# Will this change to a Trainium2 kernel pass its check?

The kernel runs 3 model parts in a row (beit, qwen317, starcoder3) on the 8 cores of one Trainium2 chip. It is written with Tile and Bass and kept as a source tree under src/, which a build step joins into one file. The check builds it, runs it in the instruction-level simulator with the race detector on, and compares the outputs with a reference. The source before the change passes.

## The change

~~~diff
--- a/src/qwen317/attention.py
+++ b/src/qwen317/attention.py
@@ -4,6 +4,7 @@
 from src.common.matmul import accumulate, flip
 from src.common.softmax import peak, weigh
 from src.common.stream import landed
+from src.common.warm import warm
 from src.qwen317.plan import part
 def score(k, at, m, turned):
     nc, s, t = k.nc, k.s, k.t
@@ -31,7 +32,7 @@
             last = nc.tensor.transpose(bank[:, i:i + 128], t.qp[:, 2 * m + e, r * 128:r * 128 + 128], t.ident[:])
     last.then_inc(s.pn, 1)
     by_act(k, t.qpts[:, m, :256 * b], bank[:, :256 * b], (s.pn, n + 1), s.fn[n % 4])
-    nc.tensor.wait_ge(s.fn[(n + 1) % 4], (n + 1) // 4)
+    warm(k, n + 1, 3)
     nc.tensor.wait_ge(s.fn[n % 4], n // 4 + 1)
     for e in range(2):
         for r in range(b):
--- a/src/schedule.py
+++ b/src/schedule.py
@@ -132,22 +132,25 @@
     at = q_qkv.product(k, at, 0, 8)
     at = q_qkv.rotate(k, at, 0)
     at = b_mlp.down(k, at, 1, 3, turned, 2)
-    n = at.n
-    at = q_qkv.turn(k, at, 0)
-    at = q_attn.score(k, at, 0, n)
-    at = q_qkv.product(k, at, 1, 8)
-    at = q_qkv.rotate(k, at, 1)
-    at = q_attn.mix(k, at, 0, u)
-    for eng in (nc.scalar, nc.vector):
-        for x in (5, 6):
-            eng.wait_ge(s.sent[x], 16)
-    at = q_attn.project(k, at, 0, at.n - 1, 10)
-    n = at.n
-    at = q_qkv.turn(k, at, 1)
-    at = q_attn.score(k, at, 1, n)
-    warm(k, at.n, 3)
-    at = q_attn.mix(k, at, 1, u + 2)
-    at = q_attn.project(k, at, 1, at.n - 1, 11)
+    warm(k, at.n, 4)
+    for m in range(2):
+        n = at.n
+        if m == 1:
+            at = q_qkv.product(k, at, 1, 8)
+            at = q_qkv.rotate(k, at, 1)
+            warm(k, at.n, 8)
+            n = at.n
+        at = q_qkv.turn(k, at, m)
+        warm(k, at.n, 3)
+        at = q_attn.score(k, at, m, n)
+        warm(k, at.n, 6)
+        at = q_attn.mix(k, at, m, u + 2 * m)
+        warm(k, at.n, 2)
+        if m == 0:
+            for eng in (nc.scalar, nc.vector):
+                for x in (5, 6):
+                    eng.wait_ge(s.sent[x], 16)
+        at = q_attn.project(k, at, m, at.n - 1, 10 + m)
     done, n = (s.pw, 2 * at.w), at.n
     at = b_mlp.up(k, at, 2, 4)
     at = q_tok.enter_sum(k, at, 0, 10)
~~~

## Review

The change moves product and rotate of half 1 behind project of half 0 in src/schedule.py and replaces a wait in src/qwen317/attention.py with a warm call. What does src/qwen317/attention.py hold around score, mix and project, and which semaphores and banks do they use?

~~~text
$ cat -n src/qwen317/attention.py | sed -n '1,80p'
1	from src.common import exchange
2	from src.common.arena import narrow, narrow16, wide
3	from src.common.evac import by_act, by_dve
4	from src.common.matmul import accumulate, flip
5	from src.common.softmax import peak, weigh
6	from src.common.stream import landed
7	from src.qwen317.plan import part
8	def score(k, at, m, turned):
9	    nc, s, t = k.nc, k.s, k.t
10	    wd = (m + 1) * 128
11	    nc.tensor.wait_ge(s.fn[turned % 4], turned // 4 + 1)
12	    nc.tensor.wait_ge(s.cp, 6)
13	    for e in range(2):
14	        w = at.w + e
15	        nc.tensor.wait_ge(s.fw[w % 2], 2 * (w // 2))
16	        nc.tensor.matmul(wide(k, w)[:, :wd], t.qkt[:, e, m * 128:wd], t.qkt[:, 2, :wd], start=True, stop=False)
17	        nc.tensor.matmul(wide(k, w)[:, m * 128:wd], t.ident[:], t.mask[:], start=False, stop=True).then_inc(s.pw, 2)
18	    for e in range(2):
19	        peak(k, at.soft + e, at.w + e, wd, t.qp[:, 2 * m + e, :wd])
20	    for e in range(2):
21	        weigh(k, at.soft + e, at.w + e, t.qp[:, 2 * m + e, :wd])
22	    return at._replace(w=at.w + 2, soft=at.soft + 2)
23	def mix(k, at, m, u):
24	    nc, s, t, n, b = k.nc, k.s, k.t, at.n, m + 1
25	    bank = narrow16(k, n)
26	    nc.tensor.wait_ge(s.fn[n % 4], n // 4)
27	    nc.tensor.wait_ge(s.sp, u + 2)
28	    for e in range(2):
29	        for r in range(b):
30	            i = (e * b + r) * 128
31	            last = nc.tensor.transpose(bank[:, i:i + 128], t.qp[:, 2 * m + e, r * 128:r * 128 + 128], t.ident[:])
32	    last.then_inc(s.pn, 1)
33	    by_act(k, t.qpts[:, m, :256 * b], bank[:, :256 * b], (s.pn, n + 1), s.fn[n % 4])
34	    nc.tensor.wait_ge(s.fn[(n + 1) % 4], (n + 1) // 4)
35	    nc.tensor.wait_ge(s.fn[n % 4], n // 4 + 1)
36	    for e in range(2):
37	        for r in range(b):
38	            i = (e * b + r) * 128
39	            last = nc.tensor.matmul(narrow(k, n + 1)[:, e * 128:e * 128 + 128], t.qval[:, r, :], t.qpts[:, m, i:i + 128], start=r == 0, stop=r == m)
40	    last.then_inc(s.pn, 1)
41	    by_act(k, t.qmix[:, m, :], narrow(k, n + 1)[:, :256], (s.pn, n + 2), s.fn[(n + 1) % 4])
42	    return at._replace(n=n + 2)
43	def project(k, at, m, mixed, x):
44	    nc, s, t = k.nc, k.s, k.t
45	    landed(k, nc.tensor, "qo_w")
46	    nc.tensor.wait_ge(s.fn[mixed % 4], mixed // 4 + 1)
47	    for i in range(2):
48	        w = at.w + i
49	        nc.tensor.wait_ge(s.fw[w % 2], 2 * (w // 2))
50	        for h in range(2):
51	            cols, half = slice(1024 * i + 512 * h, 1024 * i + 512 * h + 512), slice(512 * h, 512 * h + 512)
52	            accumulate(k, wide(k, w)[:, half], lambda e: t.qmix[:, m, e * 128:e * 128 + 128], lambda e: t.qo_w[:, e, cols], 2).then_inc(s.pw, 1)
53	            (by_act if h else by_dve)(k, part(k, m)[:, cols], wide(k, w)[:, half], (s.pw, 2 * w + 1 + h), s.fw[w % 2])
54	    send(k, x, m, (at.w, at.w + 1))
55	    return at._replace(w=at.w + 2)
56	def send(k, x, m, ends):
57	    for w in ends:
58	        k.nc.gpsimd.wait_ge(k.s.fw[w % 2], 2 * (w // 2) + 2)
59	    exchange.scatter(k, x, k.t.qgot[:, m:m + 1, :], part(k, m)[:].unsqueeze(1))
~~~

The change calls warm, imported from src.common.warm, in several new places, and its body is not yet printed. In mix, line 34 waited on fn before the write of bank n+1. Does warm itself wait on fn, and which bank does it write?

~~~text
$ cat -n src/common/warm.py | sed -n '1,40p'
1	from src.common.arena import narrow
2	def warm(k, n, count):
3	    nc, s = k.nc, k.s
4	    nc.tensor.wait_ge(s.fn[n % 4], n // 4)
5	    for _ in range(count):
6	        nc.tensor.matmul(narrow(k, n), k.t.ident[:], k.t.zeros[:], start=True, stop=True)
~~~

The whole order of the schedule matters to the moved calls, since product and rotate for half 1 now follow mix and project of half 0. The changed block of src/schedule.py begins at line 132. What follows the block, and which later waits use the counts that the block leaves behind?

~~~text
$ cat -n src/schedule.py | sed -n '126,205p'
126	    n = at.n
127	    at = b_mlp.turn(k, at, i, made)
128	    return b_mlp.down(k, at, m, i, n, sent)
129	def qwen_attention(k, at, turned):
130	    nc, s, t = k.nc, k.s, k.t
131	    u, before = at.soft, at.n - 1
132	    at = q_qkv.product(k, at, 0, 8)
133	    at = q_qkv.rotate(k, at, 0)
134	    at = b_mlp.down(k, at, 1, 3, turned, 2)
135	    n = at.n
136	    at = q_qkv.turn(k, at, 0)
137	    at = q_attn.score(k, at, 0, n)
138	    at = q_qkv.product(k, at, 1, 8)
139	    at = q_qkv.rotate(k, at, 1)
140	    at = q_attn.mix(k, at, 0, u)
141	    for eng in (nc.scalar, nc.vector):
142	        for x in (5, 6):
143	            eng.wait_ge(s.sent[x], 16)
144	    at = q_attn.project(k, at, 0, at.n - 1, 10)
145	    n = at.n
146	    at = q_qkv.turn(k, at, 1)
147	    at = q_attn.score(k, at, 1, n)
148	    warm(k, at.n, 3)
149	    at = q_attn.mix(k, at, 1, u + 2)
150	    at = q_attn.project(k, at, 1, at.n - 1, 11)
151	    done, n = (s.pw, 2 * at.w), at.n
152	    at = b_mlp.up(k, at, 2, 4)
153	    at = q_tok.enter_sum(k, at, 0, 10)
154	    warm(k, at.n, 2)
155	    at = q_tok.enter_finish(k, at, 0, 13)
156	    b_mlp.activate(k, 4, n, before)
157	    at = mlp_down(k, at, 2, 4, n, 2)
158	    b_mlp.send(k, 12, (0, 1, 2), [at.w - 1])
159	    norm.table(k)
160	    at = q_tok.enter_sum(k, at, 1, 11)
161	    warm(k, at.n, 2)
162	    at = q_tok.enter_finish(k, at, 1, 14)
163	    at = b_mlp.leave(k, at, (12,), (0, 1, 2))
164	    at = rows(k, at, t.by[:], t.brows[:], (s.nd, at.dve), (by_act, by_act))
165	    return at, done, (at.n - 2, at.n - 1)
166	def qwen_mlp(k, at, attention_done, y0):
167	    nc, s, t = k.nc, k.s, k.t
168	    nc.sync.wait_ge(*attention_done)
169	    stream.issue(k, qwen.loads(k, 4, (s.got[14], 16)))
170	    stream.issue(k, star.loads(k, 0, ()))
171	    stream.issue(k, star.loads(k, 1, ()))
172	    nc.gpsimd.wait_ge(s.got[14], 16)
173	    publish(k, 19, k.y[0], t.brows[:], y0)
174	    ups = []
175	    for m in range(2):
176	        w = at.w
177	        for i in range(2):
178	            for h in range(2):
179	                q_mlp.block(k, w + i, w, m, i, h, 13 + m)
180	        at = at._replace(w=w + 2)
181	        ups.append(w + 1)
182	    for part in (2, 3):
183	        stream.issue(k, star.loads(k, part, ((s.pw, 2 * at.w), (s.got[18], 16))))
184	    nc.gpsimd.wait_ge(s.sent[12], 16)
185	    for m in range(2):
186	        at = q_mlp.down(k, at, m, ups[m], 10 + m)
187	        q_attn.send(k, 15 + m, m, (at.w - 2, at.w - 1))
188	    nc.gpsimd.wait_ge(s.pw, 2 * at.w)
189	    exchange.grant(k, 1)
190	    norm.table(k)
191	    for m in range(2):
192	        warm(k, at.n, 5)
193	        n = at.n
194	        at = s_tok.arrive_sum(k, q_tok.leave(k, at, m, 15 + m), m, n)
195	        warm(k, at.n, 3)
196	        at = s_tok.arrive_center(k, at, m)
197	        warm(k, at.n, 3)
198	        at = s_tok.arrive_finish(k, at, m, 17 + m)
199	    at = rows(k, at, t.qy[:], t.qrows[:32, :2048], (s.fn[n % 4], n // 4 + 1), (by_act, by_act))
200	    for n in (at.n - 4, at.n - 3):
201	        nc.scalar.wait_ge(s.fn[n % 4], n // 4 + 1)
202	    nc.scalar.copy(t.qrows[:32, 2048:], t.qrows[:32, :1024]).then_inc(s.res2, 1)
203	    return at, range(at.n - 4, at.n)
204	def publish(k, x, y, out, ends):
205	    for n in ends:
~~~

The mix and score code reads qp, qkt, qval, qpts and mask tiles. Where is the q_qkv module, and which files of src define turn, product and rotate?

~~~text
$ grep -rnE 'def (turn|product|rotate|peak|weigh|by_act|by_dve|narrow|narrow16|wide|scatter|flip|accumulate|part|landed|down|up)\(' src
src/starcoder3/mlp.py:18:def turn(k, at, m, made):
src/starcoder3/mlp.py:24:def down(k, at, m, i, turned, x):
src/qwen317/mlp.py:26:def down(k, at, m, made, sent):
src/qwen317/plan.py:50:def part(k, m):
src/qwen317/qkv.py:5:def product(k, at, m, x):
src/qwen317/qkv.py:15:def rotate(k, at, m):
src/qwen317/qkv.py:37:def turn(k, at, m):
src/common/arena.py:22:def wide(k, w):
src/common/arena.py:24:def narrow(k, n):
src/common/arena.py:27:def narrow16(k, n):
src/common/stream.py:14:def landed(k, eng, *names):
src/common/evac.py:1:def by_act(k, out, bank, full, free):
src/common/evac.py:4:def by_dve(k, out, bank, full, free):
src/common/vectors.py:11:def wide(v, c):
src/common/matmul.py:2:def accumulate(k, out, left, right, n, row=None, first=0):
src/common/matmul.py:12:def flip(k, n, rows, count):
src/common/exchange.py:1:def scatter(k, x, out, in_):
src/common/softmax.py:3:def peak(k, u, w, width, p):
src/common/softmax.py:11:def weigh(k, u, w, p):
src/beit/mlp.py:27:def up(k, at, m, x):
src/beit/mlp.py:40:def turn(k, at, i, made):
src/beit/mlp.py:46:def down(k, at, m, i, turned, sent):
src/beit/ln.py:24:def turn(k, m, n):
src/beit/attention.py:25:def turn(k, n, u, e):
src/beit/qkv.py:59:def product(k, m, n, turned, bias):
~~~

src/common/warm.py line 4 waits on fn[n % 4] for n // 4, as old mix line 34 did for n+1, and line 6 writes narrow(k, n) from ident and zeros. How do product, rotate and turn in src/qwen317/qkv.py wait and count?

~~~text
$ cat -n src/qwen317/qkv.py | sed -n '1,60p'
1	from src.common.arena import narrow16, wide
2	from src.common.evac import by_act
3	from src.common.matmul import accumulate, flip
4	from src.common.types import AF, OP
5	def product(k, at, m, x):
6	    nc, s, t, w = k.nc, k.s, k.t, at.w
7	    nc.tensor.wait_ge(s.got[x], 16)
8	    nc.tensor.wait_ge(s.gd, 8)
9	    nc.tensor.wait_ge(s.fw[w % 2], 2 * (w // 2))
10	    accumulate(k, wide(k, w)[:, :512], lambda j: t.qz[:, m * 128:m * 128 + 128, j], lambda j: t.qqkv_w[:, j, :], 8).then_inc(s.pw, 2)
11	    nc.scalar.wait_ge(s.pw, 2 * w + 2)
12	    nc.scalar.copy(t.qn[:, m].rearrange("t h d -> t (h d)"), wide(k, w)[:, :384]).then_inc(s.ra, 1)
13	    nc.scalar.copy(t.qval[:, m, :], wide(k, w)[:, 384:512]).then_inc(s.fw[w % 2], 2)
14	    return at._replace(w=w + 1)
15	def rotate(k, at, m):
16	    nc, s, t = k.nc, k.s, k.t
17	    qk, v, sw, ms, rd, ra = t.qn[:, m], t.qv[:, m], t.qsw[:, m], t.qms[:, m], 3 * m, 4 * m + 1
18	    nc.scalar.wait_ge(s.ra, ra)
19	    for h in range(3):
20	        last = nc.scalar.activation(t.qjunk[:, m, h], qk[:, h], AF.Square, accum_out=ms[:, h:h + 1])
21	    last.then_inc(s.ra, 1)
22	    nc.scalar.wait_ge(s.ra, ra + 1)
23	    nc.scalar.activation(ms, ms, AF.Ln, bias=t.eps[:, 0:1], scale=1.0 / 128).then_inc(s.ra, 1)
24	    nc.scalar.wait_ge(s.ra, ra + 2)
25	    nc.scalar.activation(ms, ms, AF.Exp, scale=-0.5).then_inc(s.ra, 1)
26	    nc.vector.wait_ge(s.ra, ra)
27	    nc.vector.wait_ge(s.cd, 14)
28	    nc.vector.tensor_tensor(sw[:, :, :64], qk[:, :, 64:], t.qsg[:, m, :, :64], op=OP.mult)
29	    nc.vector.tensor_tensor(sw[:, :, 64:], qk[:, :, :64], t.qsg[:, m, :, 64:], op=OP.mult)
30	    nc.vector.tensor_tensor(v, qk, t.qcg[:, m], op=OP.mult).then_inc(s.rd, 1)
31	    nc.vector.wait_ge(s.rd, rd + 1)
32	    nc.vector.tensor_tensor(v, v, sw, op=OP.add).then_inc(s.rd, 1)
33	    nc.vector.wait_ge(s.rd, rd + 2)
34	    nc.vector.wait_ge(s.ra, ra + 3)
35	    nc.vector.tensor_tensor(t.qrot[:, m, :].rearrange("t (h d) -> t h d", h=3), v, ms.unsqueeze(2).to_broadcast([128, 3, 128]), op=OP.mult).then_inc(s.rd, 1)
36	    return at
37	def turn(k, at, m):
38	    n = at.n
39	    k.nc.tensor.wait_ge(k.s.rd, 3 * m + 3)
40	    flip(k, n, k.t.qrot[:, m, :], 3)
41	    by_act(k, k.t.qkt[:, :, m * 128:m * 128 + 128], narrow16(k, n)[:, :384].rearrange("p (h q) -> p h q", h=3), (k.s.pn, n + 1), k.s.fn[n % 4])
42	    return at._replace(n=n + 1)
~~~

The block ends with project, whose send calls exchange.scatter on slot 10 or 11, and Act and DVE wait on sent[5] and sent[6] first. What does src/common/exchange.py do with sent, got and credit?

~~~text
$ cat -n src/common/exchange.py | sed -n '1,50p'
1	def scatter(k, x, out, in_):
2	    return k.nc.gpsimd.remote_dma_broadcast_einops(
3	        out, in_, remote_sem=k.s.got[x], local_sem=k.s.sent[x], rearrange="R (S p) m f -> S (R p) m f", sizes={"p": 16})
4	def gather(k, x, out, in_):
5	    return k.nc.gpsimd.remote_dma_broadcast_einops(
6	        out, in_, remote_sem=k.s.got[x], local_sem=k.s.sent[x], repeat="R p m f -> S p m R f")
7	def gather_rows(k, x, out, in_):
8	    return k.nc.gpsimd.remote_dma_broadcast_einops(
9	        out, in_, remote_sem=k.s.got[x], local_sem=k.s.sent[x], repeat="R (m p) f -> S m R p f", sizes={"p": 16})
10	def gather_tokens(k, x, out, in_):
11	    return k.nc.gpsimd.remote_dma_broadcast_einops(
12	        out, in_, remote_sem=k.s.got[x], local_sem=k.s.sent[x], repeat="R p f -> S (R p) f")
13	def grant(k, c):
14	    return k.nc.gpsimd.remote_sem_update_broadcast(remote_sem=k.s.credit[c], local_sem=k.s.credit_sent[c])
~~~

The grep placed part in src/qwen317/plan.py at line 50, and project 0 writes it after Act and DVE wait on sent[5] and sent[6]. What is part, where are the Qwen tiles placed and who shares their bytes?

~~~text
$ cat -n src/qwen317/plan.py | sed -n '1,75p'
1	from src.common import arena
2	from src.common.arena import stack
3	from src.common.stream import by_features, by_rows
4	from src.common.types import BF, F32
5	VECTORS = ("qwen317_g_a", "qwen317_g_m", "starcoder3_g_m", "starcoder3_b_m")
6	STARTS = (0, 16, 32, 56, 80)
7	A = arena.ACTS
8	ROWS = [
9	    *stack(4_096, 0, 9, ("qvec", [128, 80], BF), ("qvecf", [128, 80], F32), ("qms", [128, 2, 3], F32), ("qy", [128, 32, 16], BF)),
10	    *stack(arena.QWEN_W, 0, 3, ("qqkv_w", [128, 16, 512], BF), ("qo_w", [128, 2, 2048], BF)),
11	    *stack(arena.QWEN_W + 24_576, 0, 5, ("qgu_w", [128, 2, 16, 768], BF)),
12	    *stack(arena.QWEN_W + 73_728, 4, 5, ("qdown_w", [128, 6, 2048], BF)),
13	    *stack(arena.QWEN_W + 73_728, 2, 3, ("qn", [128, 2, 3, 128], F32), ("qsw", [128, 2, 3, 128], F32), ("qrot", [128, 2, 384], BF),
14	           ("qjunk", [128, 2, 3, 128], BF), ("qv", [128, 2, 3, 128], F32), ("qkt", [128, 3, 256], BF), ("qval", [128, 2, 128], BF),
15	           ("qp", [128, 4, 256], BF), ("qpts", [128, 2, 512], BF), ("qmix", [128, 2, 256], BF)),
16	    *stack(A + 62_720, 0, 3, ("qcg", [128, 2, 3, 128], F32), ("qsg", [128, 2, 3, 128], F32), ("qcs", [128, 2, 2, 64], BF), ("qg", [128, 2, 128], BF)),
17	    *stack(A + 62_720, 5, 9, ("qrows", [33, 3072], BF)),
18	    *stack(A + 42_752, 2, 3, ("qz", [128, 256, 8], BF)),
19	    *stack(A + 42_752, 4, 5, ("qhall", [128, 256, 16], BF)),
20	    *stack(A + 50_944, 2, 5, ("qhs", [128, 32, 16], BF), ("qzs", [128, 32, 8], BF)),
21	    *stack(A + 52_480, 2, 6, ("qx", [128, 32, 16], F32)),
22	    *stack(A + 16_384, 3, 6, ("qgot", [128, 2, 2048], BF)),
23	    *stack(A + 30_720, 3, 6, ("qpart0", [128, 2048], BF)),
24	    *stack(A + 6_144, 3, 6, ("qpart1", [128, 2048], BF)),
25	    *stack(arena.BEIT_W, 5, 5, ("qact", [128, 2, 768], F32), ("qhr", [128, 2, 768], BF), ("qhidt", [128, 2, 768], BF)),
26	]
27	def loads(k, part, gate=None):
28	    ins, t = k.ins, k.t
29	    half = lambda i, n, h: by_features(t.qgu_w[:, i, 8 * h:8 * h + 8, :], ins[f"qwen317_w_{n}"], h)
30	    if part == 0:
31	        for n, a, b in (("q", 0, 256), ("k", 256, 384), ("v", 384, 512)):
32	            w = ins[f"qwen317_w_{n}"].rearrange("(h p j) n -> h p j n", p=128, j=8)
33	            yield f"qw{n}", [(t.qqkv_w[:, 8 * h:8 * h + 8, a:b], w[h]) for h in range(2)], gate
34	    elif part == 1:
35	        yield "qo_w", by_rows(t.qo_w, ins["qwen317_w_o"], 1024), gate
36	        yield "qwgate", half(0, "gate", 0) + half(0, "gate", 1), gate
37	    elif part < 4:
38	        yield f"qwup{part - 2}", half(1, "up", part - 2), gate
39	    else:
40	        yield "qdown", by_rows(t.qdown_w, ins["qwen317_w_down"], 1024), gate
41	def small(k, eng):
42	    ins, t, sem = k.ins, k.t, k.s.vec2
43	    for i, n in enumerate(("cos", "sin")):
44	        eng.dma_start(t.qcs[:, i], ins[f"qwen317_{n}"].rearrange("(m t) d -> t m d", t=128)).then_inc(sem, 16)
45	    for i, n in enumerate(("g_qn", "g_kn")):
46	        eng.dma_start(t.qg[:, i], ins[f"qwen317_{n}"][:].unsqueeze(0).to_broadcast([128, 128])).then_inc(sem, 16)
47	def vec(k, name):
48	    i = VECTORS.index(name)
49	    return k.t.qvecf[:, STARTS[i]:STARTS[i + 1]]
50	def part(k, m):
51	    return (k.t.qpart0, k.t.qpart1)[m]
~~~

In plan.py line 18 qz lies at A+42752 with life 2 to 3 and line 19 places qhall there too. Product 1 reads qz and now follows project 0 with its send on 10. Where over src are qz and qhall written and read?

~~~text
$ grep -rnE 'qz\b|qhall|"qzs"|qzs\b|qhs\b' src
src/qwen317/tokens.py:7:    at = norm.rms_finish(k, at, y, None, 1024, 0, t.qzs[:])
src/qwen317/tokens.py:9:    exchange.gather(k, x, spread(t.qz[:]), t.qzs[:].rearrange("p (m t) c -> p m (t c)", t=16))
src/qwen317/tokens.py:25:    at = norm.rms_finish(k, at, t.qx[:, own, :], vec(k, "qwen317_g_m"), 2048, 0, t.qhs[:, own, :])
src/qwen317/tokens.py:27:    exchange.gather(k, x, spread(t.qhall[:])[:, m:m + 1], t.qhs[:, own, :].rearrange("p (m t) c -> p m (t c)", t=16))
src/qwen317/mlp.py:14:    left, right = lambda j: t.qhall[:, m * 128:m * 128 + 128, j], lambda j: t.qgu_w[:, i, j, cols]
src/qwen317/plan.py:18:    *stack(A + 42_752, 2, 3, ("qz", [128, 256, 8], BF)),
src/qwen317/plan.py:19:    *stack(A + 42_752, 4, 5, ("qhall", [128, 256, 16], BF)),
src/qwen317/plan.py:20:    *stack(A + 50_944, 2, 5, ("qhs", [128, 32, 16], BF), ("qzs", [128, 32, 8], BF)),
src/qwen317/qkv.py:10:    accumulate(k, wide(k, w)[:, :512], lambda j: t.qz[:, m * 128:m * 128 + 128, j], lambda j: t.qqkv_w[:, j, :], 8).then_inc(s.pw, 2)
~~~

The grep showed qz filled at src/qwen317/tokens.py line 9, read at src/qwen317/qkv.py line 10, and qhall filled from line 27 of tokens.py. What does a core wait on between its project 0 and gather 13?

~~~text
$ cat -n src/qwen317/tokens.py | sed -n '1,45p'
1	from src.common import exchange, norm
2	from src.common.matmul import fold
3	from src.common.types import OP
4	from src.qwen317.plan import vec
5	def arrive(k, at, x, y):
6	    nc, s, t = k.nc, k.s, k.t
7	    at = norm.rms_finish(k, at, y, None, 1024, 0, t.qzs[:])
8	    nc.gpsimd.wait_ge(s.nd, at.dve)
9	    exchange.gather(k, x, spread(t.qz[:]), t.qzs[:].rearrange("p (m t) c -> p m (t c)", t=16))
10	    nc.vector.tensor_copy(t.qx[:].rearrange("p t (h j) -> p t h j", h=2), y.unsqueeze(2).to_broadcast([128, 32, 2, 8])).then_inc(s.nd, 1)
11	    return at._replace(dve=at.dve + 1)
12	def enter_sum(k, at, m, x):
13	    nc, s, t, n = k.nc, k.s, k.t, at.n
14	    own = slice(16 * m, 16 * m + 16)
15	    nc.tensor.wait_ge(s.got[x], 16)
16	    sums = fold(k, n, [t.qgot[:, m, :]], 16)
17	    nc.vector.wait_ge(s.nd, at.dve)
18	    nc.vector.wait_ge(s.pn, n + 1)
19	    nc.vector.tensor_tensor(t.qx[:, own, :], t.qx[:, own, :], sums, op=OP.add).then_inc(s.fn[n % 4], 1)
20	    nc.vector.wait_ge(s.fn[n % 4], n // 4 + 1)
21	    return norm.rms_sum(k, at._replace(n=n + 1), t.qx[:, own, :])
22	def enter_finish(k, at, m, x):
23	    nc, s, t = k.nc, k.s, k.t
24	    own = slice(16 * m, 16 * m + 16)
25	    at = norm.rms_finish(k, at, t.qx[:, own, :], vec(k, "qwen317_g_m"), 2048, 0, t.qhs[:, own, :])
26	    nc.gpsimd.wait_ge(s.nd, at.dve)
27	    exchange.gather(k, x, spread(t.qhall[:])[:, m:m + 1], t.qhs[:, own, :].rearrange("p (m t) c -> p m (t c)", t=16))
28	    return at
29	def leave(k, at, m, x_in):
30	    nc, s, t, n = k.nc, k.s, k.t, at.n
31	    own = slice(16 * m, 16 * m + 16)
32	    nc.tensor.wait_ge(s.got[x_in], 16)
33	    sums = fold(k, n, [t.qgot[:, m, :]], 16)
34	    nc.vector.wait_ge(s.pn, n + 1)
35	    nc.vector.tensor_tensor(t.qy[:, own, :], t.qx[:, own, :], sums, op=OP.add).then_inc(s.fn[n % 4], 1)
36	    nc.vector.wait_ge(s.fn[n % 4], n // 4 + 1)
37	    return at._replace(n=n + 1)
38	def spread(hall):
39	    return hall.rearrange("p (m r t) c -> p m r (t c)", r=8, t=16)
~~~

Of enter_sum, rms_sum and rms_finish, the latter two sit in the common norm module, and the fold over the got tile is in the matmul module. What does src/common/matmul.py hold, including flip and the fn wait of fold?

~~~text
$ grep -rnE . src/common/matmul.py
1:from src.common.arena import narrow, narrow16
2:def accumulate(k, out, left, right, n, row=None, first=0):
3:    nc = k.nc
4:    for j in range(first, n):
5:        last = nc.tensor.matmul(out, left(j), right(j), start=j == 0, stop=j == n - 1 and row is None)
6:    if row is not None:
7:        last = nc.tensor.matmul(out, k.t.one[:], row, start=False, stop=True)
8:    return last
9:def accumulate_begin(k, out, left, right, n):
10:    for j in range(n):
11:        k.nc.tensor.matmul(out, left(j), right(j), start=j == 0, stop=False)
12:def flip(k, n, rows, count):
13:    nc, s = k.nc, k.s
14:    bank = narrow16(k, n)
15:    nc.tensor.wait_ge(s.fn[n % 4], n // 4)
16:    for i in range(count):
17:        last = nc.tensor.transpose(bank[:, i * 128:i * 128 + 128], rows[:, i * 128:i * 128 + 128], k.t.ident[:])
18:    last.then_inc(s.pn, 1)
19:def fold(k, n, parts, chunks):
20:    nc, s = k.nc, k.s
21:    sums = narrow(k, n)[:, :16 * len(parts) * chunks].rearrange("p (t c) -> p t c", c=chunks)
22:    nc.tensor.wait_ge(s.fn[n % 4], n // 4)
23:    for i, part in enumerate(parts):
24:        for c in range(chunks):
25:            h, j = divmod(c, 8)
26:            last = nc.tensor.matmul(sums[:, 16 * i:16 * i + 16, c], part[:, h * 1024 + j:h * 1024 + 1024:8], k.t.sel[:], start=True, stop=True)
27:    last.then_inc(s.pn, 1)
28:    return sums
~~~

tokens.py calls norm.rms_sum and norm.rms_finish, from src/common/norm.py, between fold and gather 13. Do those functions wait on anything that another core sets?

~~~text
$ cat -n src/common/norm.py | sed -n '1,60p'
1	from src.common.arena import narrow
2	from src.common.types import AF, AX, OP
3	from src.common.vectors import long, wide
4	def table(k):
5	    k.nc.scalar.preload_act_table_set("natural_log_exp_and_others")
6	def block(tile, t, c):
7	    return tile[:, :t * c].rearrange("p (t c) -> p t c", c=c)
8	def across(k, n, step, t):
9	    nc, s = k.nc, k.s
10	    nc.tensor.wait_ge(s.fn[n % 4], n // 4)
11	    nc.tensor.wait_ge(s.nd, step)
12	    nc.tensor.matmul(narrow(k, n)[:, :t], k.t.ones[:], k.t.nsum[:, :t], start=True, stop=True).then_inc(s.pn, 1)
13	def rstd(k, at, n, t, d, eps):
14	    nc, s = k.nc, k.s
15	    r = k.t.nrstd[:, :t]
16	    nc.scalar.wait_ge(s.pn, n + 1)
17	    nc.scalar.activation(r, narrow(k, n)[:, :t], AF.Ln, bias=k.t.eps[:, eps:eps + 1], scale=1.0 / d).then_inc(s.fn[n % 4], 1)
18	    nc.scalar.wait_ge(s.fn[n % 4], n // 4 + 1)
19	    nc.scalar.activation(r, r, AF.Exp, scale=-0.5).then_inc(s.na, 1)
20	def ln_sum(k, at, x):
21	    nc, s = k.nc, k.s
22	    nc.vector.wait_ge(s.nd, at.dve)
23	    nc.vector.tensor_reduce(k.t.nsum[:, :x.shape[1]], x, axis=AX.X, op=OP.add).then_inc(s.nd, 1)
24	    return at._replace(dve=at.dve + 1)
25	def ln_center(k, at, x, d):
26	    nc, s, n, q = k.nc, k.s, at.n, at.dve
27	    _, t, c = x.shape
28	    cent, sq = block(k.t.nx, t, c), block(k.t.nsq, t, c)
29	    across(k, n, q, t)
30	    nc.vector.wait_ge(s.pn, n + 1)
31	    nc.vector.scalar_tensor_tensor(cent, wide(narrow(k, n)[:, :t], c), -1.0 / d, x, op0=OP.mult, op1=OP.add).then_inc(s.fn[n % 4], 1)
32	    nc.vector.wait_ge(s.fn[n % 4], n // 4 + 1)
33	    nc.vector.tensor_tensor(sq, cent, cent, op=OP.mult).then_inc(s.nd, 1)
34	    nc.vector.wait_ge(s.nd, q + 1)
35	    nc.vector.tensor_reduce(k.t.nsum[:, :t], sq, axis=AX.X, op=OP.add).then_inc(s.nd, 1)
36	    return at._replace(n=n + 1, dve=q + 2)
37	def ln_finish(k, at, g, b, d, eps, out):
38	    nc, s, n, q = k.nc, k.s, at.n, at.dve
39	    _, t, c = out.shape
40	    cent, sq = block(k.t.nx, t, c), block(k.t.nsq, t, c)
41	    across(k, n, q, t)
42	    nc.vector.wait_ge(s.nd, q)
43	    nc.vector.tensor_tensor(sq, cent, long(g, t), op=OP.mult).then_inc(s.nd, 1)
44	    rstd(k, at, n, t, d, eps)
45	    nc.vector.wait_ge(s.na, at.norm + 1)
46	    nc.vector.wait_ge(s.nd, q + 1)
47	    nc.vector.tensor_tensor(sq, sq, wide(k.t.nrstd[:, :t], c), op=OP.mult).then_inc(s.nd, 1)
48	    nc.vector.wait_ge(s.nd, q + 2)
49	    nc.vector.tensor_tensor(out, sq, long(b, t), op=OP.add).then_inc(s.nd, 1)
50	    return at._replace(n=n + 1, norm=at.norm + 1, dve=q + 3)
51	def rms_sum(k, at, x):
52	    nc, s, q = k.nc, k.s, at.dve
53	    _, t, c = x.shape
54	    sq = block(k.t.nsq, t, c)
55	    nc.vector.wait_ge(s.nd, q)
56	    nc.vector.tensor_tensor(sq, x, x, op=OP.mult).then_inc(s.nd, 1)
57	    nc.vector.wait_ge(s.nd, q + 1)
58	    nc.vector.tensor_reduce(k.t.nsum[:, :t], sq, axis=AX.X, op=OP.add).then_inc(s.nd, 1)
59	    return at._replace(dve=q + 2)
60	def rms_finish(k, at, x, g, d, eps, out):
~~~

norm.py lines 51 to 59 name local counts. Does rms_finish, from line 60, wait on another core?

~~~text
$ cat -n src/common/norm.py | sed -n '60,80p'
60	def rms_finish(k, at, x, g, d, eps, out):
61	    nc, s, n, q = k.nc, k.s, at.n, at.dve
62	    _, t, c = x.shape
63	    across(k, n, q, t)
64	    if g is not None:
65	        xg = block(k.t.nx, t, c)
66	        nc.vector.tensor_tensor(xg, x, long(g, t), op=OP.mult).then_inc(s.nd, 1)
67	        x, q = xg, q + 1
68	    rstd(k, at, n, t, d, eps)
69	    nc.vector.wait_ge(s.na, at.norm + 1)
70	    nc.vector.wait_ge(s.nd, q)
71	    nc.vector.tensor_tensor(out, x, wide(k.t.nrstd[:, :t], c), op=OP.mult).then_inc(s.nd, 1)
72	    return at._replace(n=n + 1, norm=at.norm + 1, dve=q + 1)
~~~

norm.py lines 60 to 72 wait on fn, nd, na and pn, with no got among them. Nothing read orders gather 13 of one core after product 1 of another. Does the check report a race on the bytes shared by qz and qhall?

## Verdict

1. The change moves product 1, which reads qz (src/qwen317/qkv.py line 10), from before mix 0 to after project 0 and its send on 10.
2. qz (256*8*2 = 4096 bytes) and qhall both begin at A+42752 (src/qwen317/plan.py lines 18 and 19). Gather 13 writes qhall half 0, 128*16*2 = 4096 bytes, so it covers qz, including the half that product 1 reads.
3. Before, product 1 preceded project 0 on the tensor engine. send waits on fw (attention.py line 58), so got[10] covered every core's qz reads, and gather 13 follows got[10] (tokens.py lines 15 to 27).
4. Now send 10 precedes product 1. Between got[10] and gather 13, tokens.py lines 16 to 26 and norm.py lines 8 to 19 and 51 to 72 wait on nd, pn, fn and na, set locally. The got[11] wait comes later (schedule.py line 160). A fast core may overwrite qz on a slow one.
5. warm keeps mix's fn wait (warm.py line 4) and adds no increment: closed.
6. Counts: product 1 takes the w after project 0's two, and their fw waits at qkv.py line 9 and attention.py line 49 follow: closed. The sent waits still precede project 0.
7. Open: the detector's rule. Data race weighs most.

Forecast: data race.

## The check

~~~text
tile_stack_beit_qwen317_starcoder3.py: 33 modules, 1300 lines
E   concourse.bass_interp.WorkerRaceCondition: Worker process crashed during simulation: 1 (exit code 1), 2 (exit code 1), 3 (exit code 1), 4 (exit code 1), 5 (exit code 1), 6 (exit code 1), 7 (exit code 1), 8 (exit code 1)
E   Worker 1 raised bass_rust.RaceCondition: Multi-core race on timed_kernel/qhall_168: prior op issued by core 0, current op issued by core 7 (detected on core 0)
E   WRITE(timed_kernel/qhall_168) without proper synchronization with prior op READ(timed_kernel/qz_167) which is core 0 PE instruction #522, but this WRITE is only synchronized with core 0 PE instructions through #521.
E   Prior Instruction I-1695 :  PE Matmult wait:S[fw1]>=18 out=[dt.float32@psum_set+1024:[[4096, 128], [1, 512]]] in=[dt.bfloat16@timed_kernel/qqkv_w_148_set:[[8192, 128], [1, 512]], dt.bfloat16@timed_kernel/qz_167_set+1024:[[2048, 128], [8, 128]]] start_tensor_calc=True stop_tensor_calc=False tile_size=(128, 128) tile_position=(0, 0)  layer=timed_kernel
E   Current Instruction I-1883 :  PL RemoteDMABroadcastHostgenTriggerAnt wait:S[nd]>=25 out=[dt.bfloat16@timed_kernel/qhall_168_set:[[4096, 128], [1, 2048]]] in=[dt.bfloat16@timed_kernel/qhs_169_set:[[512, 128], [1, 256]]] contiguous_bytes=512 remote_sem=153 remote_sem_name=got13 local_sem_update=SyncUpdate(sync_type='semaphore', id=197, ant_name='sent13', update_mode='sem-add-imm', update_value=16, update_reg=None) src_stride_d=0 src_stride_i=262144 src_stride_j=0 dst_stride_s=512 dst_stride_i=262144 dst_stride_j=0 dim_i=128 dim_j=1 dst_shared=False cce=0 cce_dtype=0 replica_group_size=8 port_peer_only=False  layer=timed_kernel
E   Prior READ AP: PhysicalAccessPattern(ap=[[2048, 128], [8, 128]], offset=1024, dtype=dt.bfloat16, dynamic_ap_info=None, memref='timed_kernel/qz_167', memsetref='timed_kernel/qz_167_set', shape_register=None, bass_ap=None)
E   Current WRITE AP: PhysicalAccessPattern(ap=[[4096, 128], [1, 256]], offset=1792, dtype=dt.bfloat16, dynamic_ap_info=None, memref='timed_kernel/qhall_168', memsetref='timed_kernel/qhall_168_set', shape_register=None, bass_ap=None)
E   Shadow view of prior READ:871
E   Shadow view of current WRITE:995
E   Prior Instruction Traceback:
E     File "test_sim_stack_beit_qwen317_starcoder3.py", line 1161, in test_tile_stack_beit_qwen317_starcoder3
E       _rtest()
E     File "test_sim_stack_beit_qwen317_starcoder3.py", line 867, in test_tile_stack_beit_qwen317_starcoder3
E       _ret = tile_stack_beit_qwen317_starcoder3_kernel(tc, ins, outs)
E     File "src/main.py:14, in tile_stack_beit_qwen317_starcoder3_kernel
E       schedule__run(tc, ins, outs)
E     File "src/schedule.py:27, in schedule__run
E       at, attention_done, y0 = schedule__qwen_attention(k, at, turned)
E     File "src/schedule.py:139, in schedule__qwen_attention
E       at = qwen317_qkv__product(k, at, 1, 8)
E     File "src/qwen317/qkv.py:10, in qwen317_qkv__product
E       common_matmul__accumulate(k, common_arena__wide(k, w)[:, :512], lambda j: t.qz[:, m * 128:m * 128 + 128, j], lambda j: t.qqkv_w[:, j, :], 8).then_inc(s.pw, 2)
E     File "src/common/matmul.py:5, in common_matmul__accumulate
E       last = nc.tensor.matmul(out, left(j), right(j), start=j == 0, stop=j == n - 1 and row is None)
E   Current Instruction Traceback:
E     File "test_sim_stack_beit_qwen317_starcoder3.py", line 1161, in test_tile_stack_beit_qwen317_starcoder3
E       _rtest()
E     File "test_sim_stack_beit_qwen317_starcoder3.py", line 867, in test_tile_stack_beit_qwen317_starcoder3
E       _ret = tile_stack_beit_qwen317_starcoder3_kernel(tc, ins, outs)
E     File "src/main.py:14, in tile_stack_beit_qwen317_starcoder3_kernel
E       schedule__run(tc, ins, outs)
E     File "src/schedule.py:27, in schedule__run
E       at, attention_done, y0 = schedule__qwen_attention(k, at, turned)
E     File "src/schedule.py:158, in schedule__qwen_attention
E       at = qwen317_tokens__enter_finish(k, at, 0, 13)
E     File "src/qwen317/tokens.py:27, in qwen317_tokens__enter_finish
E       common_exchange__gather(k, x, qwen317_tokens__spread(t.qhall[:])[:, m:m + 1], t.qhs[:, own, :].rearrange("p (m t) c -> p m (t c)", t=16))
E     File "src/common/exchange.py:5, in common_exchange__gather
E       return k.nc.gpsimd.remote_dma_broadcast_einops(
E     File "concourse/bass.py", line 830, in remote_dma_broadcast_einops
E   (The other workers' errors are in this exception's `raised`, and on stderr.)
1 failed
~~~

## Finding the cause

The verdict held: core 7's gather 13 into qhall is ordered on core 0 only through PE 521, before product 1's read of qz. A separate place for qz would keep the new order. Which rows over src are placed from BEIT_W?

~~~text
$ grep -rnE BEIT_W src
src/starcoder3/plan.py:10:    *stack(arena.BEIT_W + 12_288, 5, 7, ("sup1_w", [128, 8, 768], BF)),
src/starcoder3/plan.py:19:    *stack(arena.BEIT_W, 7, 7, *((f"sout{i}", [128, 1024], BF) for i in range(6))),
src/qwen317/plan.py:25:    *stack(arena.BEIT_W, 5, 5, ("qact", [128, 2, 768], F32), ("qhr", [128, 2, 768], BF), ("qhidt", [128, 2, 768], BF)),
src/common/arena.py:4:FIXED, BEIT_W, ACTS, QWEN_W = 0, 18_432, 43_008, 113_664
src/beit/plan.py:11:    *stack(arena.BEIT_W, 0, 1, ("bqkv_w", [128, 3, 8, 128], BF), ("bo_w", [128, 1024], BF)),
src/beit/plan.py:12:    *stack(arena.BEIT_W + 8_192, 0, 4, ("bup_w", [128, 8, 512], BF), ("bdown_w", [128, 4, 1024], BF)),
~~~

src/beit/plan.py line 11 places bqkv_w and bo_w from BEIT_W with life 0 to 1, and gather 8 fills qz on each core later. Where over src are bqkv_w and bo_w written and read?

~~~text
$ grep -rnE 'bqkv_w|bo_w' src
src/starcoder3/plan.py:21:UNDER_OUT = ("qact", "qhr", "qhidt", "bqkv_w", "bo_w", "bup_w", "bdown_w", "sup1_w")
src/beit/plan.py:11:    *stack(arena.BEIT_W, 0, 1, ("bqkv_w", [128, 3, 8, 128], BF), ("bo_w", [128, 1024], BF)),
src/beit/plan.py:38:            yield f"bw{n}", [(t.bqkv_w[:, i], ins[f"beit_w_{n}"].rearrange("(p j) n -> p j n", j=8))], None
src/beit/plan.py:45:    yield "bo_w", [(t.bo_w[:], ins["beit_w_o"][:, :])], None
src/beit/attention.py:14:    landed(k, nc.tensor, "bpos", "bo_w")
src/beit/attention.py:46:        nc.tensor.matmul(narrow(k, q), t.bmix[:], t.bo_w[:, i * 512:i * 512 + 512], start=True, stop=True).then_inc(s.pn, 1)
src/beit/qkv.py:49:    accumulate(k, bank, lambda j: bias[:, j:j + 1].to_broadcast([128, 128]), lambda j: t.bqkv_w[:, :, j, :], 8, t.bbias[:]).then_inc(s.pn, 1)
src/beit/qkv.py:56:            w, g = t.bqkv_w[:, :, j, :], vec(k, "g_a")[:, j:j + 1]
src/beit/qkv.py:65:    accumulate(k, bank, lambda j: t.bh0[:, j, m * 128:m * 128 + 128], lambda j: t.bqkv_w[:, :, j, :], 8).then_inc(s.pn, 1)
~~~

The earlier grep listed src/beit/qkv.py as definer of product at line 59. Which semaphores do its last reads of the qkv weights raise?

~~~text
$ cat -n src/beit/qkv.py | sed -n '1,80p'
1	from src.beit import ln
2	from src.beit.plan import vec
3	from src.beit.config import SCALE
4	from src.common.arena import narrow, narrow16
5	from src.common.matmul import accumulate, flip
6	from src.common.stream import landed
7	from src.common.types import AF, OP
8	from src.common.warm import warm
9	VEC, VEC2 = 16 * 5, 16 * 16
10	ORDER = "S0 S1 X0 T0 X1 T1 B0 S2 X2 W0 Q0 T2 S3 X3 W1 Q1 F0 T3 S4 X4 W2 Q2 F1 T4 W3 Q3 F2 W4 Q4 F3 F4".split()
11	def run(k, at):
12	    nc, s, t = k.nc, k.s, k.t
13	    groups = [g for g in ORDER if g[0] in "BTQF"]
14	    slot = {(g[0], int(g[1])): at.n + i for i, g in enumerate(groups)}
15	    nc.vector.wait_ge(s.vec, VEC)
16	    nc.vector.tensor_copy(t.bvecf[:, :16], t.bvec[:, :16]).then_inc(s.cd, 1)
17	    for g in ORDER:
18	        kind, m = g[0], int(g[1])
19	        if kind == "S":
20	            ln.stats(k, m)
21	        elif kind == "X":
22	            ln.scale(k, m, slot)
23	        elif kind == "W":
24	            done = sum(x[0] in "BTQF" for x in ORDER[:ORDER.index(g)])
25	            warm(k, at.n + done, 2)
26	        elif kind == "T":
27	            ln.turn(k, m, slot["T", m])
28	        elif kind == "B":
29	            fold_norm(k, slot["B", 0])
30	        elif kind == "Q":
31	            product(k, m, slot["Q", m], slot["T", m], slot["B", 0])
32	        else:
33	            turn_heads(k, m, slot["F", m], slot["Q", m])
34	    return at._replace(n=at.n + len(groups)), [slot["F", m] for m in range(5)]
35	def vectors(k):
36	    nc, s, t = k.nc, k.s, k.t
37	    nc.vector.wait_ge(s.vec2, VEC2)
38	    nc.vector.tensor_copy(t.bvecf[:, 16:], t.bvec[:, 16:]).then_inc(s.cd, 1)
39	    nc.vector.wait_ge(s.cd, 10)
40	    nc.vector.tensor_tensor(t.lsbo[:], vec(k, "ls_a"), vec(k, "b_o"), op=OP.mult).then_inc(s.cd, 1)
41	    nc.vector.tensor_tensor(t.lsbd[:], vec(k, "ls_m"), vec(k, "b_down"), op=OP.mult).then_inc(s.cd, 1)
42	def fold_norm(k, n):
43	    nc, s, t = k.nc, k.s, k.t
44	    nc.tensor.wait_ge(s.vec, VEC)
45	    landed(k, nc.tensor, "bwq", "bwk", "bwv")
46	    nc.tensor.wait_ge(s.fn[n % 4], n // 4)
47	    bias = vec(k, "b_a", f32=False)
48	    bank = narrow(k, n)[:, :384]
49	    accumulate(k, bank, lambda j: bias[:, j:j + 1].to_broadcast([128, 128]), lambda j: t.bqkv_w[:, :, j, :], 8, t.bbias[:]).then_inc(s.pn, 1)
50	    nc.vector.wait_ge(s.pn, n + 1)
51	    nc.vector.tensor_copy(t.bbiasf[:], bank).then_inc(s.fn[n % 4], 1)
52	    for eng, half in ((nc.vector, range(5)), (nc.scalar, range(5, 8))):
53	        eng.wait_ge(s.pn, n + 1)
54	        eng.wait_ge(s.cd, 7)
55	        for j in half:
56	            w, g = t.bqkv_w[:, :, j, :], vec(k, "g_a")[:, j:j + 1]
57	            last = nc.vector.tensor_scalar(w, w, g, None, op0=OP.mult) if eng is nc.vector else nc.scalar.activation(w, w, AF.Copy, scale=g)
58	        last.then_inc(s.cd, 1)
59	def product(k, m, n, turned, bias):
60	    nc, s, t = k.nc, k.s, k.t
61	    nc.tensor.wait_ge(s.fn[n % 4], n // 4)
62	    nc.tensor.wait_ge(s.fn[turned % 4], turned // 4 + 1)
63	    nc.tensor.wait_ge(s.cd, 9)
64	    bank = narrow(k, n)[:, :384]
65	    accumulate(k, bank, lambda j: t.bh0[:, j, m * 128:m * 128 + 128], lambda j: t.bqkv_w[:, :, j, :], 8).then_inc(s.pn, 1)
66	    nc.vector.wait_ge(s.pn, n + 1)
67	    nc.vector.wait_ge(s.fn[bias % 4], bias // 4 + 1)
68	    nc.vector.tensor_tensor(t.bqkv[:, m, :], bank, t.bbiasf[:], op=OP.add).then_inc(s.fn[n % 4], 1)
69	def turn_heads(k, m, n, made):
70	    nc, s, t = k.nc, k.s, k.t
71	    nc.tensor.wait_ge(s.fn[made % 4], made // 4 + 1)
72	    flip(k, n, t.bqkv[:, m, :256], 2)
73	    nc.scalar.wait_ge(s.pn, n + 1)
74	    for e in range(2):
75	        rows = slice(64 * e, 64 * e + 64)
76	        nc.scalar.activation(t.bqkt[rows, e, m * 128:m * 128 + 128], narrow16(k, n)[rows, :128], AF.Copy, scale=SCALE)
77	    nc.scalar.copy(t.bqkt[:, 2, m * 128:m * 128 + 128], narrow16(k, n)[:, 128:256]).then_inc(s.fn[n % 4], 1)
~~~

A move of qz must stay clear of every row that lives in stages 2 and 3. Which lines of the common files place rows with stack?

~~~text
$ grep -rnE 'stack\(|arena\.[A-Z_]+|ROWS' src/common
src/common/arena.py:5:def stack(offset, born, dies, *items):
src/common/consts.py:3:ROWS = stack(
src/common/consts.py:6:) + stack(13_824, 0, 9, ("zeros", [128, 512], BF))
~~~

After product 1 the bytes at BEIT_W would next go to qact, which src/qwen317/plan.py line 25 places there with life 5. Where over src are qact, qhr and qhidt written and read, so that the order after product 1 can be judged?

~~~text
$ grep -rnE 'qact|qhr|qhidt|\bsout' src
src/starcoder3/tokens.py:41:    exchange.gather_tokens(k, x_out, getattr(t, f"sout{3 * m + i}")[:], t.srows[:, 3 * m + i, :])
src/starcoder3/plan.py:19:    *stack(arena.BEIT_W, 7, 7, *((f"sout{i}", [128, 1024], BF) for i in range(6))),
src/starcoder3/plan.py:21:UNDER_OUT = ("qact", "qhr", "qhidt", "bqkv_w", "bo_w", "bup_w", "bdown_w", "sup1_w")
src/qwen317/mlp.py:21:        nc.scalar.activation(t.qact[:, m, cols], bank, AF.Silu).then_inc(s.fw[w % 2], 1)
src/qwen317/mlp.py:25:        nc.vector.tensor_tensor(t.qhr[:, m, cols], t.qact[:, m, cols], bank, op=OP.mult).then_inc(s.fw[w % 2], 1)
src/qwen317/mlp.py:29:    flip(k, n, t.qhr[:, m, :], 6)
src/qwen317/mlp.py:30:    by_dve(k, t.qhidt[:, m, :], narrow16(k, n)[:, :768], (s.pn, n + 1), s.fn[n % 4])
src/qwen317/mlp.py:40:            accumulate(k, wide(k, w)[:, half], lambda c: t.qhidt[:, m, c * 128:c * 128 + 128], lambda c: t.qdown_w[:, c, cols], 6).then_inc(s.pw, 1)
src/qwen317/plan.py:25:    *stack(arena.BEIT_W, 5, 5, ("qact", [128, 2, 768], F32), ("qhr", [128, 2, 768], BF), ("qhidt", [128, 2, 768], BF)),
src/schedule.py:19:        done = {(k.s.end, 4): [v[:] for n, v in vars(t).items() if n[:4] != "sout" and n not in star.UNDER_OUT] + [psum[:, :]]}
src/schedule.py:22:        done |= {(k.s.got[27 + i], 16): [getattr(t, f"sout{i}")[:]] for i in range(6)}
src/schedule.py:36:                    nc.sync.dma_start(outs[2][128 * m:128 * m + 128, 1024 * i:1024 * i + 1024], getattr(t, f"sout{3 * m + i}")[:])
~~~

BEIT_W to BEIT_W+8192 has no row between stages 1 and 5; bqkv_w reads end in pn increments at src/beit/qkv.py line 65. But src/starcoder3/plan.py line 21 lists UNDER_OUT tiles. What does src/schedule.py lines 10 to 49 do with that list?

~~~text
$ cat -n src/schedule.py | sed -n '10,49p'
10	from src.qwen317 import attention as q_attn, mlp as q_mlp, plan as qwen, qkv as q_qkv, tables, tokens as q_tok
11	from src.starcoder3 import mlp as s_mlp, plan as star, tokens as s_tok
12	def run(tc, ins, outs):
13	    nc = tc.nc
14	    base = -(-nc.sbuf_base // 32) * 32
15	    with nc.sbuf_tensor("arena", [128, arena.SBUF // 2], BF), nc.psum_tensor("psum", [128, 4096], F32) as psum:
16	        t = arena.place(nc, base, consts.ROWS + beit.ROWS + qwen.ROWS + star.ROWS)
17	        k = SimpleNamespace(tc=tc, nc=nc, ins=ins, outs=outs, s=sems.take(tc), t=t, psum=psum, load={}, dmas=0)
18	        k.y = [nc.dram_tensor(f"y{i}", list(outs[i].shape), BF) for i in range(2)]
19	        done = {(k.s.end, 4): [v[:] for n, v in vars(t).items() if n[:4] != "sout" and n not in star.UNDER_OUT] + [psum[:, :]]}
20	        done |= {(k.s.got[21], 16): [getattr(t, n)[:] for n in star.UNDER_OUT]}
21	        done |= {(k.s.got[19 + i], 16): [k.y[i][:, :]] for i in range(2)}
22	        done |= {(k.s.got[27 + i], 16): [getattr(t, f"sout{i}")[:]] for i in range(6)}
23	        with tc.tile_critical(name="layers", done=done):
24	            begin(k)
25	            at = beit_front(k)
26	            at, turned = beit_handover(k, at)
27	            at, attention_done, y0 = qwen_attention(k, at, turned)
28	            at, y1 = qwen_mlp(k, at, attention_done, y0)
29	            star_mlp(k, at, y1)
30	            finish(k)
31	        with tc.If(nc.sync.partition_id() == 0):
32	            for i in range(2):
33	                nc.sync.dma_start(outs[i][:, :], k.y[i][:, :])
34	            for m in range(2):
35	                for i in range(3):
36	                    nc.sync.dma_start(outs[2][128 * m:128 * m + 128, 1024 * i:1024 * i + 1024], getattr(t, f"sout{3 * m + i}")[:])
37	def finish(k):
38	    nc, s = k.nc, k.s
39	    for x in range(33):
40	        if x not in (7, 9):
41	            nc.gpsimd.wait_ge(s.sent[x], 16)
42	    for c in range(2):
43	        nc.gpsimd.wait_ge(s.credit_sent[c], 16)
44	    for eng in (nc.tensor, nc.scalar, nc.vector, nc.gpsimd):
45	        eng.drain().then_inc(s.end, 1)
46	def begin(k):
47	    nc, s, t = k.nc, k.s, k.t
48	    stream.issue(k, beit.loads(k, 0))
49	    vectors.load(k, nc.scalar, s.vec, t.bvec, [f"beit_{n}" for n in beit.VECTORS[:2]])
~~~

Line 21 of src/starcoder3/plan.py is the list that keeps tiles under the sout rows apart. What exactly are that list's text and its neighbours, and how are the sout rows placed?

~~~text
$ cat -n src/starcoder3/plan.py | sed -n '1,40p'
1	from src.common import arena
2	from src.common.arena import stack
3	from src.common.stream import by_features, by_rows
4	from src.common.types import BF, F32
5	A, Q = arena.ACTS, arena.QWEN_W
6	ROWS = [
7	    *stack(14_848, 0, 9, ("srow", [1, 768], BF)),
8	    *stack(6_144, 0, 9, ("pick", [33, 32], BF)),
9	    *stack(Q, 4, 7, ("sup0_w", [128, 16, 768], BF)),
10	    *stack(arena.BEIT_W + 12_288, 5, 7, ("sup1_w", [128, 8, 768], BF)),
11	    *stack(Q + 36_864, 6, 7, ("sdown_w", [128, 6, 3072], BF)),
12	    *stack(A + 10_240, 5, 6, ("shall0", [128, 128, 24], BF)),
13	    *stack(A + 24_576, 5, 7, ("shall1", [128, 128, 24], BF)),
14	    *stack(A + 37_376, 5, 7, ("sx", [128, 32, 24], F32), ("shs", [128, 32, 24], BF)),
15	    *stack(Q + 86_016, 6, 7, ("shr", [128, 2, 768], BF)),
16	    *stack(A, 7, 7, ("spart", [128, 2, 3072], BF), ("shidt", [128, 2, 768], BF)),
17	    *stack(A + 42_752, 7, 7, ("srows", [16, 6, 1024], BF)),
18	    *stack(Q + 73_728, 7, 7, ("sgot", [128, 2, 3072], BF)),
19	    *stack(arena.BEIT_W, 7, 7, *((f"sout{i}", [128, 1024], BF) for i in range(6))),
20	]
21	UNDER_OUT = ("qact", "qhr", "qhidt", "bqkv_w", "bo_w", "bup_w", "bdown_w", "sup1_w")
22	def loads(k, part, gates):
23	    up, t = k.ins["starcoder3_w_up"], k.t
24	    for gate in gates:
25	        k.nc.sync.wait_ge(*gate)
26	    if part == 0:
27	        yield "sup0", [d for h in range(2) for d in by_features(t.sup0_w[:, 8 * h:8 * h + 8, :], up, h)], None
28	    elif part == 1:
29	        yield "sup1", by_features(t.sup1_w, up, 2), None
30	        yield "sbias", [(t.qrows[32:33, :], k.ins["starcoder3_b_down"][:].unsqueeze(0))], None
31	    else:
32	        a, b = ((0, 4), (4, 6))[part - 2]
33	        yield f"sdown{part - 2}", by_rows(t.sdown_w[:, a:b], k.ins["starcoder3_w_down"][128 * a:128 * b, :], 1024), None
34	def up_weight(k, j, cols):
35	    return k.t.sup0_w[:, j, cols] if j < 16 else k.t.sup1_w[:, j - 16, cols]
~~~

The choice also depends on how the current loop stands, since a patch of the schedule is the other way out. What are the exact lines of the changed block in src/schedule.py?

~~~text
$ cat -n src/schedule.py | sed -n '129,172p'
129	def qwen_attention(k, at, turned):
130	    nc, s, t = k.nc, k.s, k.t
131	    u, before = at.soft, at.n - 1
132	    at = q_qkv.product(k, at, 0, 8)
133	    at = q_qkv.rotate(k, at, 0)
134	    at = b_mlp.down(k, at, 1, 3, turned, 2)
135	    warm(k, at.n, 4)
136	    for m in range(2):
137	        n = at.n
138	        if m == 1:
139	            at = q_qkv.product(k, at, 1, 8)
140	            at = q_qkv.rotate(k, at, 1)
141	            warm(k, at.n, 8)
142	            n = at.n
143	        at = q_qkv.turn(k, at, m)
144	        warm(k, at.n, 3)
145	        at = q_attn.score(k, at, m, n)
146	        warm(k, at.n, 6)
147	        at = q_attn.mix(k, at, m, u + 2 * m)
148	        warm(k, at.n, 2)
149	        if m == 0:
150	            for eng in (nc.scalar, nc.vector):
151	                for x in (5, 6):
152	                    eng.wait_ge(s.sent[x], 16)
153	        at = q_attn.project(k, at, m, at.n - 1, 10 + m)
154	    done, n = (s.pw, 2 * at.w), at.n
155	    at = b_mlp.up(k, at, 2, 4)
156	    at = q_tok.enter_sum(k, at, 0, 10)
157	    warm(k, at.n, 2)
158	    at = q_tok.enter_finish(k, at, 0, 13)
159	    b_mlp.activate(k, 4, n, before)
160	    at = mlp_down(k, at, 2, 4, n, 2)
161	    b_mlp.send(k, 12, (0, 1, 2), [at.w - 1])
162	    norm.table(k)
163	    at = q_tok.enter_sum(k, at, 1, 11)
164	    warm(k, at.n, 2)
165	    at = q_tok.enter_finish(k, at, 1, 14)
166	    at = b_mlp.leave(k, at, (12,), (0, 1, 2))
167	    at = rows(k, at, t.by[:], t.brows[:], (s.nd, at.dve), (by_act, by_act))
168	    return at, done, (at.n - 2, at.n - 1)
169	def qwen_mlp(k, at, attention_done, y0):
170	    nc, s, t = k.nc, k.s, k.t
171	    nc.sync.wait_ge(*attention_done)
172	    stream.issue(k, qwen.loads(k, 4, (s.got[14], 16)))
~~~

Lines 12 to 36 of src/schedule.py and line 21 of plan.py showed that tiles under the sout rows are handed over on got[21], the sout tiles on got[27] to got[32], and the remaining tiles on end; qz at BEIT_W would join that list. Line 139 still runs product 1 after project 0. Does moving qz off the qhall bytes clear the check?

The detector names core 7's gather 13 (tokens.py line 27) writing qhall on core 0 while product 1 (qkv.py line 10) reads qz, ordered only through PE 521, one before the read, 522. Both tiles begin at A+42752 (plan.py lines 18 and 19). Line 139 of schedule.py now runs product 1 after project 0 at line 153, so got[10], the newest remote wait before gather 13, no longer covers that read. The bytes from BEIT_W to BEIT_W+8192 hold no other row in stages 2 and 3. Its earlier bqkv_w reads precede grant 0 through a pn wait, gather 8 follows credit[0], and qact is written after pw waits that follow product 1. Since sout lies there later, qz joins UNDER_OUT.

~~~diff
--- a/src/qwen317/plan.py
+++ b/src/qwen317/plan.py
@@ -15,7 +15,7 @@
            ("qp", [128, 4, 256], BF), ("qpts", [128, 2, 512], BF), ("qmix", [128, 2, 256], BF)),
     *stack(A + 62_720, 0, 3, ("qcg", [128, 2, 3, 128], F32), ("qsg", [128, 2, 3, 128], F32), ("qcs", [128, 2, 2, 64], BF), ("qg", [128, 2, 128], BF)),
     *stack(A + 62_720, 5, 9, ("qrows", [33, 3072], BF)),
-    *stack(A + 42_752, 2, 3, ("qz", [128, 256, 8], BF)),
+    *stack(arena.BEIT_W, 2, 3, ("qz", [128, 256, 8], BF)),
     *stack(A + 42_752, 4, 5, ("qhall", [128, 256, 16], BF)),
     *stack(A + 50_944, 2, 5, ("qhs", [128, 32, 16], BF), ("qzs", [128, 32, 8], BF)),
     *stack(A + 52_480, 2, 6, ("qx", [128, 32, 16], F32)),
--- a/src/starcoder3/plan.py
+++ b/src/starcoder3/plan.py
@@ -18,7 +18,7 @@
     *stack(Q + 73_728, 7, 7, ("sgot", [128, 2, 3072], BF)),
     *stack(arena.BEIT_W, 7, 7, *((f"sout{i}", [128, 1024], BF) for i in range(6))),
 ]
-UNDER_OUT = ("qact", "qhr", "qhidt", "bqkv_w", "bo_w", "bup_w", "bdown_w", "sup1_w")
+UNDER_OUT = ("qz", "qact", "qhr", "qhidt", "bqkv_w", "bo_w", "bup_w", "bdown_w", "sup1_w")
 def loads(k, part, gates):
     up, t = k.ins["starcoder3_w_up"], k.t
     for gate in gates:
~~~

The race between qz and qhall should vanish, and the placement should hold, because BEIT_W to BEIT_W+4096 has no other row in stages 2 and 3. The check likely passes with the new order and the added warm calls intact; the remaining risk is another remote write that relied on product 1.

~~~text
tile_stack_beit_qwen317_starcoder3.py: 33 modules, 1300 lines
Relative error of output 0 in the simulator: 3.371e-03
Relative error of output 1 in the simulator: 4.970e-03
Relative error of output 2 in the simulator: 5.536e-03
1 passed
~~~

The fix was run again with one part left out at a time (lines of the changed kernel):
- src/qwen317/plan.py:18: needed; without it: E   concourse.bass_interp.WorkerRaceCondition: Worker process crashed during simulation: 1 (exit code 1), 2 (exit code 1), 3 (exit code 1), 4 (exit code 1), 5 (exit code 1), 6 (exit code 1), 7 (exit c
- src/starcoder3/plan.py:21: not needed, the check passes without it.

What is left of the fix, which passes:

~~~diff
--- a/src/qwen317/plan.py
+++ b/src/qwen317/plan.py
@@ -15,7 +15,7 @@
            ("qp", [128, 4, 256], BF), ("qpts", [128, 2, 512], BF), ("qmix", [128, 2, 256], BF)),
     *stack(A + 62_720, 0, 3, ("qcg", [128, 2, 3, 128], F32), ("qsg", [128, 2, 3, 128], F32), ("qcs", [128, 2, 2, 64], BF), ("qg", [128, 2, 128], BF)),
     *stack(A + 62_720, 5, 9, ("qrows", [33, 3072], BF)),
-    *stack(A + 42_752, 2, 3, ("qz", [128, 256, 8], BF)),
+    *stack(arena.BEIT_W, 2, 3, ("qz", [128, 256, 8], BF)),
     *stack(A + 42_752, 4, 5, ("qhall", [128, 256, 16], BF)),
     *stack(A + 50_944, 2, 5, ("qhs", [128, 32, 16], BF), ("qzs", [128, 32, 8], BF)),
     *stack(A + 52_480, 2, 6, ("qx", [128, 32, 16], F32)),
~~~

## Why

In src/qwen317/plan.py, qz and qhall both began at A+42752. The change put product 1, which reads qz, after project 0 and its send on 10 in src/schedule.py. Gather 13 follows a wait on got[10], which therefore no longer covered another core's product 1. The run raised RaceCondition: core 7's write to qhall was synchronized with core 0's PE only through instruction 521, and the qz read was 522. With qz alone moved to BEIT_W and the new order kept, the check passed; without that move it failed again with WorkerRaceCondition.

Here the shared bytes held while product 1 stood ahead of the send on 10, failed once it came after that send, and the later read held when qz and qhall had separate bytes.

Read before the verdict: src/qwen317/attention.py:1-80, src/common/warm.py:1-40, src/schedule.py:126-205, src/qwen317/qkv.py:1-60, src/common/exchange.py:1-50, src/qwen317/plan.py:1-75, src/qwen317/tokens.py:1-45, src/common/norm.py:1-60, src/common/norm.py:60-80.
